# Will this change to a Trainium2 kernel pass its check?

The kernel runs 3 model parts in a row (aimv2, helium, llama1b) on the 8 cores of one Trainium2 chip. It is written with Tile and Bass and kept as a source tree under src/, which a build step joins into one file. The check builds it, runs it in the instruction-level simulator with the race detector on, and compares the outputs with a reference. The source before the change passes.

## The change

~~~diff
--- a/src/aimv2/mlp_up.py
+++ b/src/aimv2/mlp_up.py
@@ -12,10 +12,10 @@
             n = lane.add(lane.engine.tensor_scalar(w[:, i, :], w[:, i, :], g, None, ALU.mult))
         p.at["gained", id(w), i] = n
     lane.over(w)
-def squares(k, p, t):
+def squares(k, p, t, lane):
     x = p.x1R[t]
-    p.at["squared", t] = k.dve.add(k.nc.vector.tensor_tensor(p.sq[t][:], x[:], x[:], ALU.mult))
-    k.dve.over(x, p.sq[t])
+    p.at["squared", t] = lane.add(lane.engine.tensor_tensor(p.sq[t][:], x[:], x[:], ALU.mult))
+    lane.over(x, p.sq[t])
 def products(k, p, t, part):
     nc, i = k.nc, turn_of(t) % 2
     gate, up = k.bank[GATE[i]], k.bank[UP[i]]
--- a/src/aimv2/norm.py
+++ b/src/aimv2/norm.py
@@ -1,32 +1,33 @@
-from src.aimv2.config import EPS, KT, TILES, WIDTH
+from src.aimv2.config import EPS, KT, WIDTH
 from src.common import matmul, norms
 from src.common.arena import wide
 from src.common.types import P
 from src.common.warm import warm
-def run(k, p):
+def pair(k, p, first):
     nc, act, dve, pool, pe = k.nc, k.act, k.dve, k.pool, k.pe
-    squared = [act.add(norms.square_rows(nc, p.h[t][:], p.ssq[t][:], p.x[t][:], WIDTH)) for t in range(TILES)]
-    turned = []
-    def copy_out(lane, copy, t):
-        lane.wait(turned[t])
-        lane.add(copy(p.hT[:, :, t * P : (t + 1) * P], wide(k.bank[t])[:].rearrange("p (k c) -> p k c", k=KT)))
-        lane.over(k.bank[t], p.hT)
-    for t in range(TILES):
-        if t:
-            warm(k, 7, 2)
-        pool.wait(squared[t])
-        n = pool.add(norms.add_eps(nc.gpsimd, p.ssq[t][:], p.ssq[t][:], EPS))
-        pool.wait(n)
-        n = pool.add(norms.inverse_root(k, p.r[t][:], p.ssq[t][:]))
-        pool.over(p.ssq[t])
-        dve.wait(n)
-        n = dve.add(norms.scale_rows(nc, nc.vector, p.h[t][:], p.x[t][:], p.r[t][:]))
-        dve.over(p.x[t], p.r[t])
-        pe.wait(n)
-        out = wide(k.bank[t])[:].rearrange("p (k c) -> p k c", k=KT)
-        turned.append(pe.add(matmul.turn_blocks(nc, out, p.h[t], k.consts.ident, matmul.even_blocks(KT))))
-        pe.over(p.h[t])
-        if t:
-            copy_out(dve, nc.vector.tensor_copy, t - 1)
-    copy_out(act, nc.scalar.copy, TILES - 1)
+    i, tiles = first // 2, (first, first + 1)
+    mean, r = p.ssq[i], p.r[i]
+    a = act.add(norms.square_rows(nc, p.h[first][:], mean[:, 0:1], p.x[first][:], WIDTH))
+    b = dve.add(norms.square_rows_with_eps(nc, p.h[first + 1][:], mean[:, 1:2], p.x[first + 1][:], WIDTH, EPS))
+    dve.wait(a)
+    n = dve.add(norms.add_eps(nc.vector, mean[:, 0:1], mean[:, 0:1], EPS))
+    pool.wait(b, n)
+    n = pool.add(norms.inverse_root(k, r[:], mean[:]))
+    pool.over(mean)
+    dve.wait(n)
+    for j, t in enumerate(tiles):
+        p.at["scaled", t] = dve.add(norms.scale_rows(nc, nc.vector, p.h[t][:], p.x[t][:], r[:, j : j + 1]))
+    dve.over(p.x[first], p.x[first + 1], p.h[first], p.h[first + 1], r)
+def turn(k, p, t, lane):
+    bank = k.bank[t]
+    out = wide(bank)[:].rearrange("p (k c) -> p k c", k=KT)
+    k.pe.wait(p.at["scaled", t])
+    n = k.pe.add(matmul.turn_blocks(k.nc, out, p.h[t], k.consts.ident, matmul.even_blocks(KT)))
+    k.pe.over(p.h[t])
+    warm(k, 7, 1)
+    lane.wait(n)
+    dst = p.hT[:, :, t * P : (t + 1) * P]
+    inst = k.nc.scalar.copy(dst, out) if lane is k.act else k.nc.vector.tensor_copy(dst, out)
+    p.at["turned", t] = lane.add(inst)
+    lane.over(bank, p.hT)
 
--- a/src/aimv2/plan.py
+++ b/src/aimv2/plan.py
@@ -34,8 +34,8 @@
     **per(TILES, "x1s", [P, P], BF16),
     **per(TILES, "ys", [P, P], BF16),
     **per(TILES, "yn", [P, P], BF16),
-    **per(TILES, "ssq", [P, 1], F32),
-    **per(TILES, "r", [P, 1], F32),
+    **per(TILES // 2, "ssq", [P, 2], F32),
+    **per(TILES // 2, "r", [P, 2], F32),
     **per(TILES, "nmax", [P, 1], F32),
     **per(TILES, "rsum", [P, 1], F32),
     **per(TILES, "rinv", [P, 1], F32),
--- a/src/aimv2/qkv.py
+++ b/src/aimv2/qkv.py
@@ -1,16 +1,22 @@
 from src.aimv2.config import KT, SCALE, TILES
 from src.common.types import ACT, ALU, P
 Q, K, V = 4, 5, 6
+def gains(k, p, lane, tiles):
+    for i in tiles:
+        tensor = (p.w1a, p.w1b)[i // 4]
+        w, g = tensor[:, i % 4, :, :], k.consts.gains1[:, i : i + 1]
+        inst = k.nc.scalar.activation(w, w, ACT.Copy, scale=g) if lane is k.act else k.nc.vector.tensor_scalar(w, w, g, None, ALU.mult)
+        p.at["gained", i] = lane.add(inst)
+        lane.over(tensor)
 def products(k, p):
-    nc, dve, pe = k.nc, k.dve, k.pe
+    nc, pe = k.nc, k.pe
     q, kk, v = k.bank[Q], k.bank[K], k.bank[V]
     values = v[:].rearrange("p (t c) -> p t c", t=TILES)
-    k.take(dve, "gains1")
     k.take(pe, Q, K, V)
+    pe.wait(*(p.at["turned", t] for t in range(TILES)))
     for i in range(KT):
         w = (p.w1a, p.w1b)[i // 4][:, i % 4, :, :]
-        n = dve.add(nc.vector.tensor_scalar(w, w, k.consts.gains1[:, i : i + 1], None, ALU.mult))
-        pe.wait(n)
+        pe.wait(p.at["gained", i])
         one = dict(start=i == 0, stop=i == KT - 1)
         p.at["asked"] = pe.add(nc.tensor.matmul(q[:], w[:, 0, :], p.hT[:, i, :], **one))
         p.at["keyed"] = pe.add(nc.tensor.matmul(kk[:], w[:, 1, :], p.hT[:, i, :], **one))
--- a/src/common/core.py
+++ b/src/common/core.py
@@ -11,11 +11,19 @@
         self.consts = Consts(self.arena, self.touched)
         self.stream = Stream(tc)
         self.exchange = None
-        self.held = {}
+        self.held, self.busy = {}, set()
     def take(self, lane, *names):
+        self.wait_for(lane, *names)
+        for name in names:
+            if isinstance(name, int):
+                assert name not in self.busy, f"bank {name} is still in use"
+                self.busy.add(name)
+    def wait_for(self, lane, *names):
+        assert not self.busy & set(names), f"of banks {names} one is still in use"
         lane.wait(*(self.held.get(name) for name in names))
     def give(self, mark, *names):
         for name in names:
             self.held[name] = mark
+            self.busy.discard(name)
         return mark
 
--- a/src/common/norms.py
+++ b/src/common/norms.py
@@ -1,6 +1,8 @@
 from src.common.types import ACT, ALU
 def square_rows(nc, junk, ssq, x, width):
     return nc.scalar.activation(junk, x, ACT.Square, scale=width**-0.5, accum_out=ssq)
+def square_rows_with_eps(nc, junk, mean, x, width, eps):
+    return nc.vector.tensor_tensor_reduce(junk, x, x, 1.0 / width, eps, ALU.mult, ALU.add, mean)
 def add_eps(engine, out, mean, eps):
     return engine.tensor_scalar(out, mean, eps, None, ALU.add)
 def inverse_root(k, r, shifted):
--- a/src/common/warm.py
+++ b/src/common/warm.py
@@ -1,6 +1,6 @@
 def warm(k, number, n):
     nc, bank, zeros = k.nc, k.bank[number], k.consts.blank
-    k.take(k.pe, number, "blank")
+    k.wait_for(k.pe, number, "blank")
     for _ in range(n):
         inst = nc.tensor.matmul(bank[:], zeros[:, 0:128], zeros[:], start=True, stop=True)
     k.pe.add(inst)
--- a/src/helium/loads.py
+++ b/src/helium/loads.py
@@ -1,13 +1,14 @@
 from src.common.types import P
 from src.helium.config import HEADS
-def load_front(k, b, after):
+def load_front(k, b, half, after):
     ins, loads = k.ins, []
-    for w, first in ((b.wqkv, 0), (b.wtwin, 1024)):
-        for c, n, name in ((0, HEADS * P, "helium_w_q"), (HEADS * P, P, "helium_w_k"), (HEADS * P + P, P, "helium_w_v")):
-            src = ins[name][first : first + 1024, :].rearrange("(k p) c -> p k c", p=P)
-            loads.append((w, w[:, :, c : c + n], src))
-    for raw, name in ((b.cosn, "helium_cos"), (b.sinn, "helium_sin")):
-        loads.append((raw, raw[:], ins[name][:, :].rearrange("(t p) c -> p t c", p=P)))
+    w, first = ((b.wqkv, 0), (b.wtwin, 1024))[half]
+    for c, n, name in ((0, HEADS * P, "helium_w_q"), (HEADS * P, P, "helium_w_k"), (HEADS * P + P, P, "helium_w_v")):
+        src = ins[name][first : first + 1024, :].rearrange("(k p) c -> p k c", p=P)
+        loads.append((w, w[:, :, c : c + n], src))
+    if half:
+        for raw, name in ((b.cosn, "helium_cos"), (b.sinn, "helium_sin")):
+            loads.append((raw, raw[:], ins[name][:, :].rearrange("(t p) c -> p t c", p=P)))
     k.stream.load("load_helium", loads, after=after)
 def load_back(k, b, after):
     src = k.ins["helium_w_o"][:, :].rearrange("(k p) c -> p k c", p=P)
--- a/src/schedule.py
+++ b/src/schedule.py
@@ -41,19 +41,26 @@
             play(k, "aimv2", aimv2(k, a, b, c))
             play(k, "helium", helium(k, a, b, c))
 def enter(k, a, b):
+    act, dve = k.act, k.dve
     return [
         (a_loads.load_entry, a),
         (consts.first,),
         CUT,
-        (warm, 7, 19),
-        (a_norm.run, a),
-        (a_loads.load_rest, a),
-        (h_loads.load_front, b, []),
+        (warm, 7, 8),
         (gains.turn, 7, 1),
         CUT,
+        (warm, 7, 7),
+        (a_norm.pair, a, 0), (a_norm.turn, a, 0, dve), (a_norm.turn, a, 1, act),
+        (a_norm.pair, a, 2),
+        (a_loads.load_rest, a),
+        (h_loads.load_front, b, 0, []),
+        (a_norm.turn, a, 2, act), (a_norm.turn, a, 3, dve),
+        (a_qkv.gains, a, act, range(4)), (a_qkv.gains, a, dve, range(4, 8)),
         (a_qkv.products, a),
-        (a_up.gains, a, k.dve, a.wg, range(8)),
+        (a_up.gains, a, dve, a.wg, range(8)), (a_up.gains, a, act, a.wu, range(4)),
         (a_qkv.copies, a),
+        (a_up.gains, a, dve, a.wu, range(4, 8)),
+        CUT,
         (consts.rest,),
         CUT,
     ]
@@ -63,26 +70,24 @@
     on_dve, on_act = (lambda t: (a_att.copy, a, t, k.dve)), (lambda t: (a_att.copy, a, t, k.act))
     o, o_send = a_project.run, a_project.send
     u, sums, roots, act, turn, down, sq = a_up.products, a_up.sums, a_up.roots, a_up.activate, a_up.turn, a_down.run, a_up.squares
-    gain = lambda lane, *tiles: (a_up.gains, a, lane, a.wu, tiles)
     return [
         (s, a, t1), (s, a, t2), (e, a, t1), (s, a, t3), (e, a, t2), (s, a, t0), (w, a, t1), (e, a, t3),
         on_dve(t1), (m, a, t1), (m_send, a, t1), (w, a, t2), (e, a, t0), on_act(t2), (m, a, t2), (m_send, a, t2),
-        (w, a, t3), on_dve(t3), gain(k.act, 0), (m, a, t3), (m_send, a, t3), (w, a, t0), (o, a, t1), (o_send, a, t1),
-        on_dve(t0), gain(k.act, 1), (m, a, t0), (m_send, a, t0), (o, a, t2), (o_send, a, t2),
-        gain(k.act, 2, 3), gain(k.dve, 4, 5, 6, 7),
-        (sq, a, t1), (u, a, t1, 0), (u, a, t1, 1), (sums, a, t1), (roots, a, t1), (act, a, t1),
-        (o, a, t3), (o_send, a, t3), (o, a, t0), (o_send, a, t0),
-        (sq, a, t2), (sums, a, t2), (roots, a, t2),
-        (u, a, t2, 0), (turn, a, t1), (u, a, t2, 1), (act, a, t2), (down, a, t1), (a_down.send, a, t1),
+        (w, a, t3), on_dve(t3), (m, a, t3), (m_send, a, t3), (w, a, t0), (o, a, t1), (o_send, a, t1),
+        on_dve(t0), (m, a, t0), (m_send, a, t0), (o, a, t2), (o_send, a, t2),
+        (warm, 4, 4), (sq, a, t1, k.dve), (u, a, t1, 0), (u, a, t1, 1), (sums, a, t1), (sq, a, t2, k.dve), (roots, a, t1),
+        (o, a, t3), (o_send, a, t3), (o, a, t0), (o_send, a, t0), (act, a, t1),
+        (h_loads.load_front, b, 1, [a.x1s[t0]]),
+        (sq, a, t3, k.pool), (sq, a, t0, k.pool),
+        (u, a, t2, 0), (sums, a, t2), (roots, a, t2), (turn, a, t1), (u, a, t2, 1), (act, a, t2), (down, a, t1), (a_down.send, a, t1),
+        (u, a, t3, 0), (sums, a, t3), (roots, a, t3), (turn, a, t2), (u, a, t3, 1), (act, a, t3), (down, a, t2), (a_down.send, a, t2),
         CUT, (gains.turn, 1, 2), CUT,
+        (a_fold.run, a, t1), (a_fold.send, a, t1), (a_fold.rows, a, t1),
+        (turn, a, t3), (down, a, t3), (a_down.send, a, t3),
         (h_weights.add_up, b, range(4)),
-        (sq, a, t3), (sums, a, t3), (roots, a, t3),
-        (u, a, t3, 0), (turn, a, t2), (u, a, t3, 1), (act, a, t3), (down, a, t2), (a_down.send, a, t2),
-        (a_fold.run, a, t1), (a_fold.send, a, t1), (a_fold.rows, a, t1),
+        (a_fold.run, a, t2), (a_fold.send, a, t2), (a_fold.rows, a, t2),
         (h_weights.add_up, b, range(4, 8)), (h_weights.angles, b),
-        (h_loads.load_back, b, [a.ys[t1]]), (l_loads.load_cache, c, "k", []),
-        (turn, a, t3), (down, a, t3), (a_down.send, a, t3),
-        (a_fold.run, a, t2), (a_fold.send, a, t2), (a_fold.rows, a, t2),
+        (h_loads.load_back, b, [a.ys[t2]]), (l_loads.load_cache, c, "k", []),
     ]
 def helium(k, a, b, c):
     u, act, turn, down, sq, sums, roots = a_up.products, a_up.activate, a_up.turn, a_down.run, a_up.squares, a_up.sums, a_up.roots
@@ -96,9 +101,8 @@
     def mix(t):
         return [(h_att.mix, b, t, 0), (h_att.mix, b, t, 1), (h_att.send, b, t)]
     return [
-        *front(0),
-        (sq, a, t0), (sums, a, t0), (roots, a, t0),
-        (u, a, t0, 0), *rotate(0), (u, a, t0, 1), (act, a, t0),
+        (u, a, t0, 0), (sums, a, t0), (roots, a, t0), (u, a, t0, 1),
+        *front(0), (act, a, t0), *rotate(0),
         (a_fold.run, a, t3), (a_fold.send, a, t3), (a_fold.rows, a, t3),
         (l_loads.load_front, c, [b.qkT]),
         *soften(0), (turn, a, t0), (down, a, t0), (a_down.send, a, t0), *mix(0),
~~~

## Review

The diff reorders src/schedule.py heavily, gives a_up.squares a lane argument and issues a_up.gains, sums and roots at other places. What does src/aimv2/mlp_up.py, the file of these calls, read and wait for in each function, and which banks does it take?

~~~text
$ cat -n src/aimv2/mlp_up.py | sed -n '1,75p'
1	from src.aimv2.config import EPS, GAIN_M, HID, HIDDEN, KT, STAT, turn_of
2	from src.common import matmul, norms
3	from src.common.arena import wide
4	from src.common.types import ACT, ALU, P
5	GATE, UP, TURN = (4, 6), (5, 7), (0, 1)
6	def gains(k, p, lane, w, tiles):
7	    for i in tiles:
8	        g = k.consts.gains1[:, GAIN_M + i : GAIN_M + i + 1]
9	        if lane is k.act:
10	            n = lane.add(k.nc.scalar.activation(w[:, i, :], w[:, i, :], ACT.Copy, scale=g))
11	        else:
12	            n = lane.add(lane.engine.tensor_scalar(w[:, i, :], w[:, i, :], g, None, ALU.mult))
13	        p.at["gained", id(w), i] = n
14	    lane.over(w)
15	def squares(k, p, t):
16	    x = p.x1R[t]
17	    p.at["squared", t] = k.dve.add(k.nc.vector.tensor_tensor(p.sq[t][:], x[:], x[:], ALU.mult))
18	    k.dve.over(x, p.sq[t])
19	def products(k, p, t, part):
20	    nc, i = k.nc, turn_of(t) % 2
21	    gate, up = k.bank[GATE[i]], k.bank[UP[i]]
22	    if part == 0:
23	        k.take(k.pe, GATE[i], UP[i])
24	    for j in range(part * KT // 2, (part + 1) * KT // 2):
25	        one = dict(start=j == 0, stop=j == KT - 1)
26	        k.pe.wait(p.at.get(("gained", id(p.wg), j)), p.at.get(("gained", id(p.wu), j)))
27	        nc.tensor.matmul(gate[:, 0:HIDDEN], p.x1R[t][:, j, :], p.wg[:, j, :], **one)
28	        inst = nc.tensor.matmul(up[:, 0:HIDDEN], p.x1R[t][:, j, :], p.wu[:, j, :], **one)
29	    p.at["multiplied", t] = k.pe.add(inst)
30	    k.pe.over(p.x1R[t], p.wg, p.wu, gate, up)
31	def sums(k, p, t):
32	    number = TURN[turn_of(t) % 2]
33	    bank = k.bank[number]
34	    k.take(k.pe, number)
35	    k.pe.wait(p.at["squared", t])
36	    column = k.consts.stat[:, STAT : STAT + 1]
37	    p.at["summed", t] = k.pe.add(matmul.accumulate(k.nc, bank[:, 0:1], [(p.sq[t][:, j, :], column) for j in range(KT)]))
38	    k.pe.over(p.sq[t], bank)
39	def roots(k, p, t):
40	    nc, number = k.nc, TURN[turn_of(t) % 2]
41	    bank = k.bank[number]
42	    k.dve.wait(p.at["summed", t])
43	    n = k.give(k.dve.add(norms.add_eps(nc.vector, p.mean[t][:], bank[:, 0:1], 4 * EPS)), number)
44	    k.dve.over(bank)
45	    k.pool.wait(n)
46	    n = p.at["rooted", t] = k.pool.add(norms.inverse_root(k, p.rh[t][:], p.mean[t][:]))
47	    k.pool.over(p.mean[t])
48	    k.dve.wait(n)
49	    p.at["halved", t] = k.dve.add(norms.twice_square(nc, p.c[t][:], p.rh[t][:]))
50	    k.dve.over(p.rh[t], p.c[t])
51	def activate(k, p, t):
52	    nc, i = k.nc, turn_of(t) % 2
53	    gate, up = k.bank[GATE[i]], k.bank[UP[i]]
54	    k.take(k.act, ("tanh", i))
55	    k.act.wait(p.at["multiplied", t], p.at["rooted", t])
56	    n = k.act.add(nc.scalar.activation(p.tanh[i][:], gate[:, 0:HIDDEN], ACT.Tanh, scale=p.rh[t][:]))
57	    k.act.over(p.rh[t])
58	    k.take(k.dve, ("gate", i), ("hid", i))
59	    k.dve.wait(n)
60	    n = k.dve.add(nc.vector.scalar_tensor_tensor(p.gate[i][:], p.tanh[i][:], 1.0, gate[:, 0:HIDDEN], ALU.add, ALU.mult))
61	    k.give(n, GATE[i], ("tanh", i))
62	    k.dve.over(gate, p.tanh[i])
63	    k.dve.wait(n, p.at["halved", t])
64	    n = k.dve.add(nc.vector.scalar_tensor_tensor(p.hid[i][:], up[:, 0:HIDDEN], p.c[t][:], p.gate[i][:], ALU.mult, ALU.mult))
65	    p.at["hidden", t] = k.give(n, UP[i], ("gate", i))
66	    k.dve.over(up, p.gate[i], p.c[t], p.hid[i])
67	def turn(k, p, t):
68	    nc, i = k.nc, turn_of(t) % 2
69	    bank = k.bank[TURN[i]]
70	    out = wide(bank)[:, 0 : 3 * P].rearrange("p (j c) -> p j c", j=3)
71	    k.take(k.pe, TURN[i])
72	    k.pe.wait(p.at["hidden", t])
73	    n = k.pe.add(matmul.turn_blocks(nc, out, p.hid[i], k.consts.ident, HID))
74	    k.give(n, ("hid", i))
75	    k.pe.over(p.hid[i])
~~~

Answered: sums takes bank 0 or 1, products takes 4 and 5 or 6 and 7, activate frees GATE and UP, roots frees the sums bank. The diff moves these calls and core.py now asserts on banks in use. In what order did src/schedule.py, from the diff, issue them, and what surrounds them?

~~~text
$ cat -n src/schedule.py | sed -n '1,80p'
1	from contextlib import ExitStack
2	from src.aimv2 import attention as a_att
3	from src.aimv2 import fold as a_fold
4	from src.aimv2 import loads as a_loads
5	from src.aimv2 import mlp_down as a_down
6	from src.aimv2 import mlp_up as a_up
7	from src.aimv2 import norm as a_norm
8	from src.aimv2 import plan as a_plan
9	from src.aimv2 import project as a_project
10	from src.aimv2 import qkv as a_qkv
11	from src.common import arena, consts, exchange, gains
12	from src.common.core import Core
13	from src.common.play import CUT, play
14	from src.common.warm import warm
15	from src.helium import attention as h_att
16	from src.helium import loads as h_loads
17	from src.helium import norm as h_norm
18	from src.helium import plan as h_plan
19	from src.helium import project as h_project
20	from src.helium import qkv as h_qkv
21	from src.helium import weights as h_weights
22	from src.llama1b import cache as l_cache
23	from src.llama1b import enter as l_enter
24	from src.llama1b import loads as l_loads
25	from src.llama1b import mix as l_mix
26	from src.llama1b import plan as l_plan
27	from src.llama1b import project as l_project
28	from src.llama1b import qkv as l_qkv
29	from src.llama1b import scores as l_scores
30	def run(tc, ins, outs):
31	    with ExitStack() as stack:
32	        k = Core(tc, ins, outs, stack)
33	        k.pid = k.nc.gpsimd.partition_id()
34	        a = a_plan.Plan(k.arena)
35	        b = h_plan.Plan(k.arena, a.receive_end)
36	        c = l_plan.Plan(k.arena, b.work_end, b.receive_end)
37	        k.gains = gains.Gains(k.arena, k.consts.end, arena.CONSTS_END)
38	        k.own_slot = (k.nc.vector.partition_id() % 4) * 2
39	        with exchange.opened(tc, a.received + b.received + c.received, 32) as k.exchange, tc.manual_schedule():
40	            play(k, "enter", enter(k, a, b))
41	            play(k, "aimv2", aimv2(k, a, b, c))
42	            play(k, "helium", helium(k, a, b, c))
43	def enter(k, a, b):
44	    return [
45	        (a_loads.load_entry, a),
46	        (consts.first,),
47	        CUT,
48	        (warm, 7, 19),
49	        (a_norm.run, a),
50	        (a_loads.load_rest, a),
51	        (h_loads.load_front, b, []),
52	        (gains.turn, 7, 1),
53	        CUT,
54	        (a_qkv.products, a),
55	        (a_up.gains, a, k.dve, a.wg, range(8)),
56	        (a_qkv.copies, a),
57	        (consts.rest,),
58	        CUT,
59	    ]
60	def aimv2(k, a, b, c):
61	    t1, t2, t3, t0 = 1, 2, 3, 0
62	    s, e, w, m, m_send = a_att.scores, a_att.exponents, a_att.weights, a_att.mix, a_att.send
63	    on_dve, on_act = (lambda t: (a_att.copy, a, t, k.dve)), (lambda t: (a_att.copy, a, t, k.act))
64	    o, o_send = a_project.run, a_project.send
65	    u, sums, roots, act, turn, down, sq = a_up.products, a_up.sums, a_up.roots, a_up.activate, a_up.turn, a_down.run, a_up.squares
66	    gain = lambda lane, *tiles: (a_up.gains, a, lane, a.wu, tiles)
67	    return [
68	        (s, a, t1), (s, a, t2), (e, a, t1), (s, a, t3), (e, a, t2), (s, a, t0), (w, a, t1), (e, a, t3),
69	        on_dve(t1), (m, a, t1), (m_send, a, t1), (w, a, t2), (e, a, t0), on_act(t2), (m, a, t2), (m_send, a, t2),
70	        (w, a, t3), on_dve(t3), gain(k.act, 0), (m, a, t3), (m_send, a, t3), (w, a, t0), (o, a, t1), (o_send, a, t1),
71	        on_dve(t0), gain(k.act, 1), (m, a, t0), (m_send, a, t0), (o, a, t2), (o_send, a, t2),
72	        gain(k.act, 2, 3), gain(k.dve, 4, 5, 6, 7),
73	        (sq, a, t1), (u, a, t1, 0), (u, a, t1, 1), (sums, a, t1), (roots, a, t1), (act, a, t1),
74	        (o, a, t3), (o_send, a, t3), (o, a, t0), (o_send, a, t0),
75	        (sq, a, t2), (sums, a, t2), (roots, a, t2),
76	        (u, a, t2, 0), (turn, a, t1), (u, a, t2, 1), (act, a, t2), (down, a, t1), (a_down.send, a, t1),
77	        CUT, (gains.turn, 1, 2), CUT,
78	        (h_weights.add_up, b, range(4)),
79	        (sq, a, t3), (sums, a, t3), (roots, a, t3),
80	        (u, a, t3, 0), (turn, a, t2), (u, a, t3, 1), (act, a, t3), (down, a, t2), (a_down.send, a, t2),
~~~

Answered: in the old enter gains.turn stands before a CUT and a_qkv.products after it, and dve took "gains1" in products; the diff drops that take and adds asserts on busy banks. Where over src are takes, gives, held names and gains1 used, so that each removed or new wait has its two sides?

~~~text
$ grep -rnE '\.take\(|give\(|gains1|\.held|squares\(|warm\(|\.gains\b' src
src/aimv2/norm.py:16:            warm(k, 7, 2)
src/aimv2/project.py:7:    k.take(k.pe, t)
src/aimv2/project.py:15:    k.give(k.act.add(nc.scalar.copy(p.x1f[t][:], out)), t)
src/aimv2/fold.py:8:    k.take(k.pe, BANK)
src/aimv2/fold.py:13:    k.give(n, BANK)
src/aimv2/fold.py:20:    k.take(k.pe, BANK)
src/aimv2/fold.py:25:    k.give(k.act.add(nc.scalar.copy(p.yn[t][:], out)), BANK)
src/aimv2/attention.py:8:    k.take(k.pe, t)
src/aimv2/attention.py:19:    k.give(n, t)
src/aimv2/attention.py:27:    k.take(k.pe, number)
src/aimv2/attention.py:38:    p.at["copied", t] = k.give(lane.add(inst), number)
src/aimv2/attention.py:43:    k.take(k.pe, number)
src/aimv2/attention.py:48:    k.give(k.act.add(nc.scalar.copy(p.mixs[t][:], bank[:, 0:P])), number)
src/aimv2/mlp_down.py:10:        k.take(k.pe, BANKS[g])
src/aimv2/mlp_down.py:18:        k.give(n, BANKS[g])
src/aimv2/mlp_up.py:8:        g = k.consts.gains1[:, GAIN_M + i : GAIN_M + i + 1]
src/aimv2/mlp_up.py:15:def squares(k, p, t):
src/aimv2/mlp_up.py:23:        k.take(k.pe, GATE[i], UP[i])
src/aimv2/mlp_up.py:34:    k.take(k.pe, number)
src/aimv2/mlp_up.py:43:    n = k.give(k.dve.add(norms.add_eps(nc.vector, p.mean[t][:], bank[:, 0:1], 4 * EPS)), number)
src/aimv2/mlp_up.py:54:    k.take(k.act, ("tanh", i))
src/aimv2/mlp_up.py:58:    k.take(k.dve, ("gate", i), ("hid", i))
src/aimv2/mlp_up.py:61:    k.give(n, GATE[i], ("tanh", i))
src/aimv2/mlp_up.py:65:    p.at["hidden", t] = k.give(n, UP[i], ("gate", i))
src/aimv2/mlp_up.py:71:    k.take(k.pe, TURN[i])
src/aimv2/mlp_up.py:74:    k.give(n, ("hid", i))
src/aimv2/mlp_up.py:78:    p.at["turned", t] = k.give(k.act.add(nc.scalar.copy(p.hidT[t][0:96, 2, :], out[0:96, 2, :])), TURN[i])
src/aimv2/loads.py:7:    first = gains.loads(k, k.gains.first, gains.FIRST)
src/aimv2/loads.py:26:        *gains.loads(k, k.gains.second, gains.SECOND),
src/aimv2/qkv.py:8:    k.take(dve, "gains1")
src/aimv2/qkv.py:9:    k.take(pe, Q, K, V)
src/aimv2/qkv.py:12:        n = dve.add(nc.vector.tensor_scalar(w, w, k.consts.gains1[:, i : i + 1], None, ALU.mult))
src/aimv2/qkv.py:26:    p.at["q"] = k.give(act.add(nc.scalar.activation(p.qT[:], q[:], ACT.Copy, scale=SCALE)), Q)
src/aimv2/qkv.py:29:    p.at["k"] = k.give(dve.add(nc.vector.tensor_copy(p.kT[:], kk[:])), K)
src/aimv2/qkv.py:32:    p.at["v"] = k.give(act.add(nc.scalar.copy(p.v[:], v[:].rearrange("p (t c) -> p t c", t=TILES))), V)
src/schedule.py:37:        k.gains = gains.Gains(k.arena, k.consts.end, arena.CONSTS_END)
src/schedule.py:55:        (a_up.gains, a, k.dve, a.wg, range(8)),
src/schedule.py:66:    gain = lambda lane, *tiles: (a_up.gains, a, lane, a.wu, tiles)
src/common/warm.py:1:def warm(k, number, n):
src/common/warm.py:3:    k.take(k.pe, number, "blank")
(97 lines in all)
~~~

Answered in part: the list stops at src/common/warm.py, so the gives and takes in src/helium are not shown, and gains1 is not shown given. What do the files of src/common hold: take, over, Stream and gains.turn?

~~~text
$ grep -rnE '^class |def |wait|give|take|over\(|CUT|after|queue|dma' src/common
src/common/warm.py:1:def warm(k, number, n):
src/common/warm.py:3:    k.take(k.pe, number, "blank")
src/common/warm.py:7:    k.pe.over(bank)
src/common/arena.py:18:class Arena:
src/common/arena.py:19:    def __init__(self, nc, stack):
src/common/arena.py:25:    def place(self, name, shape, dtype, at, end=SLAB):
src/common/arena.py:33:    def lay(self, places, at, end, prefix=""):
src/common/arena.py:38:def wide(bank):
src/common/gains.py:5:class Gains:
src/common/gains.py:6:    def __init__(self, arena_, at, end):
src/common/gains.py:9:def loads(k, raw, inputs):
src/common/gains.py:15:def turn(k, number, which):
src/common/gains.py:19:    k.take(k.pe, number)
src/common/gains.py:21:    k.pe.over(raw)
src/common/gains.py:22:    k.dve.wait(n)
src/common/gains.py:23:    k.give(k.dve.add(nc.vector.tensor_copy(columns[:], wide(bank)[:, 0:rows])), number, f"gains{which}")
src/common/gains.py:24:    k.dve.over(bank)
src/common/core.py:5:class Core(Lanes):
src/common/core.py:6:    def __init__(self, tc, ins, outs, stack):
src/common/core.py:15:    def take(self, lane, *names):
src/common/core.py:16:        lane.wait(*(self.held.get(name) for name in names))
src/common/core.py:17:    def give(self, mark, *names):
src/common/stream.py:2:class Stream:
src/common/stream.py:3:    def __init__(self, tc):
src/common/stream.py:7:    def load(self, name, loads, queue="sync", after=()):
src/common/stream.py:8:        done, count, engine = {}, {}, getattr(self.nc, queue)
src/common/stream.py:10:            if after:
src/common/stream.py:11:                engine.keepalive_nop([engine.lower_ap(t[:]) for t in after])
src/common/stream.py:12:                done[self.ring[self.next % RING], 16] = [t[:] for t in after]
src/common/stream.py:17:                engine.dma_start(dst, src).then_inc(self.ring[i], 16)
src/common/lanes.py:4:class Mark:
src/common/lanes.py:8:class Lane:
src/common/lanes.py:9:    def __init__(self, tc, engine, name):
src/common/lanes.py:12:    def begin(self, section, done):
src/common/lanes.py:14:    def add(self, inst):
src/common/lanes.py:18:    def wait(self, *marks):
src/common/lanes.py:21:                self.engine.wait_ge(m.lane.sem, m.n)
src/common/lanes.py:22:    def over(self, *tensors):
src/common/lanes.py:24:class Lanes:
src/common/lanes.py:25:    def __init__(self, tc):
(91 lines in all)
~~~

The diff changes ssq and r in src/aimv2/plan.py and loads the helium weights at another place. Where does this file place ssq, r, sq, h, x, x1s, wu, wg and ys in memory?

~~~text
$ cat -n src/aimv2/plan.py | sed -n '1,80p'
1	from src.aimv2.config import HIDDEN, KT, TILES, TOKENS
2	from src.common import arena
3	from src.common.places import Places, per
4	from src.common.types import BF16, CORES, F32, P
5	ENTRY = {
6	    **per(TILES, "x", [P, KT * P], BF16),
7	    **per(TILES, "h", [P, KT * P], BF16),
8	    "hT": ([P, KT, TOKENS], BF16),
9	}
10	SQUARES = per(TILES, "sq", [P, KT, P], BF16)
11	WEIGHTS = {
12	    "w1a": ([P, KT // 2, 3, P], BF16),
13	    "w1b": ([P, KT // 2, 3, P], BF16),
14	    "wo": ([P, KT, P], BF16),
15	    "wg": ([P, KT, HIDDEN], BF16),
16	    "wu": ([P, KT, HIDDEN], BF16),
17	    "wd": ([P, 3, KT * P], BF16),
18	}
19	SOFTMAX = {**per(TILES, "P", [P, TOKENS], BF16), **per(TILES, "PT", [P, TILES, P], BF16)}
20	HEADS = {
21	    "qT": ([P, TOKENS], BF16),
22	    "kT": ([P, TOKENS], BF16),
23	    "v": ([P, TILES, P], BF16),
24	}
25	ROWS = {
26	    **per(2, "tanh", [P, HIDDEN], F32),
27	    **per(2, "gate", [P, HIDDEN], F32),
28	    **per(2, "hid", [P, HIDDEN], BF16),
29	}
30	WORK = {
31	    "xs": ([P, TILES, P], BF16),
32	    **per(TILES, "mixs", [P, P], BF16),
33	    **per(TILES, "x1f", [P, P], F32),
34	    **per(TILES, "x1s", [P, P], BF16),
35	    **per(TILES, "ys", [P, P], BF16),
36	    **per(TILES, "yn", [P, P], BF16),
37	    **per(TILES, "ssq", [P, 1], F32),
38	    **per(TILES, "r", [P, 1], F32),
39	    **per(TILES, "nmax", [P, 1], F32),
40	    **per(TILES, "rsum", [P, 1], F32),
41	    **per(TILES, "rinv", [P, 1], F32),
42	    **per(TILES, "mean", [P, 1], F32),
43	    **per(TILES, "rh", [P, 1], F32),
44	    **per(TILES, "c", [P, 1], F32),
45	}
46	DOWN = {**per(TILES, "dns", [P, KT, P], BF16), **per(TILES, "hidT", [P, 3, P], BF16)}
47	RECEIVE = {
48	    **per(TILES, "mixR", [P, CORES, P], BF16),
49	    **per(TILES, "x1R", [P, CORES, P], BF16),
50	    **per(TILES, "dnR", [P, CORES, P], BF16),
51	    **per(TILES - 1, "zR", [P, CORES, P], BF16),
52	    **per(TILES, "yN", [P, CORES, P], BF16),
53	}
54	class Plan(Places):
55	    def __init__(self, arena_):
56	        super().__init__(arena_, "a_")
57	        self.at = {}
58	        self.lay(ENTRY, arena.ENTRY, arena.ENTRY_END)
59	        self.lay(SQUARES, arena.ENTRY_KEYS, arena.ENTRY_END)
60	        self.lay(WEIGHTS, arena.WEIGHTS1, arena.WEIGHTS1_END)
61	        self.lay(SOFTMAX, arena.SOFTMAX1, arena.HEADS1)
62	        self.lay(HEADS, arena.HEADS1, arena.HIDDEN1)
63	        self.lay(WORK, self.lay(ROWS, arena.HIDDEN1, arena.WORK3), arena.WORK3)
64	        self.lay(DOWN, arena.WORK3, arena.WORK3_END)
65	        self.receive_end = self.receive(RECEIVE, arena.RECEIVE, arena.RECEIVE_END)
~~~

Answered: plan.py lays sq from arena.ENTRY_KEYS to ENTRY_END, in the region of x, h and hT, and wu with the weights. Stream.load names the "after" tiles in a keepalive_nop and in done. The region constants were not shown. How do arena.ENTRY, ENTRY_KEYS and the weight regions in arena.py, named by plan.py, lie in bytes?

~~~text
$ cat -n src/common/arena.py | sed -n '1,45p'
1	from src.common.types import BF16, F32, P
2	SLAB = 206 * 1024
3	BANKS = 8
4	K = 1024
5	ENTRY, ENTRY_KEYS, ENTRY_END = 0, 16 * K, 24 * K
6	WEIGHTS1, WEIGHTS1_END = 24 * K, 49 * K
7	WORK1, WORK1_END = 49 * K, 88 * K
8	SOFTMAX1 = WORK1
9	HEADS1 = WORK1 + 8 * K
10	HIDDEN1 = WORK1 + 12 * K
11	WORK3, WORK3_END = WORK1_END - 11 * K, WORK1_END
12	WEIGHTS2, WEIGHTS2_END = 88 * K, 112 * K
13	TWIN2, TWIN2_END = WEIGHTS2 + 8 * K, WEIGHTS2 + 16 * K
14	WORK2, WORK2_END = 112 * K, 132 * K
15	CONSTS, CONSTS_END = 132 * K, 136 * K
16	RECEIVE, RECEIVE_END = 136 * K, 206 * K
17	assert RECEIVE_END <= SLAB
18	class Arena:
19	    def __init__(self, nc, stack):
20	        self.nc = nc
21	        self.slab = stack.enter_context(nc.sbuf_tensor("slab", [P, SLAB // 2], BF16))
22	        self.base = nc.sbuf_base - SLAB
23	        self.bank = [stack.enter_context(nc.psum_tensor(f"bank{i}", [P, 512], F32)) for i in range(BANKS)]
24	        self.used = {}
25	    def place(self, name, shape, dtype, at, end=SLAB):
26	        size = 2 if dtype == BF16 else 4
27	        for n in shape[1:]:
28	            size *= n
29	        assert at % 64 == 0 and at + size <= end, (name, at, size, end)
30	        tensor = self.nc.alloc_sbuf_tensor_at(name, list(shape), dtype, offset=self.base + at)
31	        self.used[name] = (at, at + size)
32	        return tensor, -(-(at + size) // 64) * 64
33	    def lay(self, places, at, end, prefix=""):
34	        out = {}
35	        for name, (shape, dtype) in places.items():
36	            out[name], at = self.place(prefix + name, shape, dtype, at, end)
37	        return out, at
38	def wide(bank):
39	    return bank.bitcast(BF16)
~~~

Answered: hT, at x and h's end, shares 16 K to 24 K with sq, and ENTRY spans 0 to 24 K with other regions behind. The diff splits load_front for b.wqkv and b.wtwin. Where over src are wtwin, wqkv, cosn, sinn placed, written and read?

~~~text
$ grep -rnE 'wtwin|wqkv|cosn|sinn|ENTRY|TWIN2|WORK2|add_up|x1s' src
src/aimv2/project.py:12:    n = k.dve.add(nc.vector.tensor_copy(p.x1s[t][:], out))
src/aimv2/project.py:13:    k.dve.over(p.x1s[t])
src/aimv2/project.py:18:    k.exchange.gather(p.x1R[t][:], p.x1s[t][:], "R p c -> S p R c")
src/aimv2/plan.py:5:ENTRY = {
src/aimv2/plan.py:34:    **per(TILES, "x1s", [P, P], BF16),
src/aimv2/plan.py:58:        self.lay(ENTRY, arena.ENTRY, arena.ENTRY_END)
src/aimv2/plan.py:59:        self.lay(SQUARES, arena.ENTRY_KEYS, arena.ENTRY_END)
src/schedule.py:78:        (h_weights.add_up, b, range(4)),
src/schedule.py:82:        (h_weights.add_up, b, range(4, 8)), (h_weights.angles, b),
src/common/arena.py:5:ENTRY, ENTRY_KEYS, ENTRY_END = 0, 16 * K, 24 * K
src/common/arena.py:13:TWIN2, TWIN2_END = WEIGHTS2 + 8 * K, WEIGHTS2 + 16 * K
src/common/arena.py:14:WORK2, WORK2_END = 112 * K, 132 * K
src/llama1b/plan.py:10:FRONT_A = {"wqkv0": ([P, FIRST, COLUMNS], BF16)}
src/llama1b/plan.py:11:FRONT_B = {"wqkv1": ([P, KT - FIRST, COLUMNS], BF16)}
src/llama1b/plan.py:13:ANGLES = {"cosn": ([SEQS, 32], BF16), "sinn": ([SEQS, 32], BF16)}
src/llama1b/plan.py:44:        self.lay(CACHE, arena.ENTRY, arena.ENTRY_END)
src/llama1b/plan.py:45:        self.lay(FRONT_A, arena.TWIN2, arena.TWIN2_END)
src/llama1b/plan.py:48:        self.lay(ANGLES, work_at, arena.WORK2_END)
src/llama1b/plan.py:52:        return self.wqkv[0][:, i, :] if i < FIRST else self.wqkv[1][:, i - FIRST, :]
src/llama1b/loads.py:11:        for w, tiles in ((c.wqkv[0], slice(0, FIRST)), (c.wqkv[1], slice(FIRST, KT))):
src/llama1b/loads.py:13:    for raw, name in ((c.cosn, "cos"), (c.sinn, "sin")):
src/llama1b/qkv.py:9:        pool.add(g.tensor_copy(c.cosf[:, i, :], c.cosn[:]))
src/llama1b/qkv.py:10:        pool.add(g.tensor_scalar(c.sinf[:, i, :], c.sinn[:], sign, None, ALU.mult))
src/llama1b/qkv.py:12:    pool.over(c.cosn, c.sinn, c.cosf, c.sinf, c.spread)
src/llama1b/qkv.py:18:    k.pe.over(c.xg, *c.wqkv)
src/helium/plan.py:6:    "wqkv": ([P, KT, COLUMNS], BF16),
src/helium/plan.py:7:    "wtwin": ([P, KT, COLUMNS], BF16),
src/helium/plan.py:11:    "cosn": ([P, TILES, 64], BF16),
src/helium/plan.py:12:    "sinn": ([P, TILES, 64], BF16),
src/helium/plan.py:41:        self.work_end = self.lay(WORK, arena.WORK2, arena.WORK2_END)
src/helium/weights.py:3:def add_up(k, b, tiles):
src/helium/weights.py:7:        n = k.act.add(k.nc.scalar.activation(b.wtwin[:, i, :], b.wtwin[:, i, :], ACT.Copy, scale=high))
src/helium/weights.py:10:            b.wqkv[:, i, :], b.wqkv[:, i, :], low, b.wtwin[:, i, :], ALU.mult, ALU.add))
src/helium/weights.py:11:    k.dve.over(b.wqkv, b.wtwin)
src/helium/weights.py:14:    for wide, raw in ((b.cosf, b.cosn), (b.sinf, b.sinn)):
src/helium/weights.py:17:    k.pool.over(b.cosn, b.sinn, b.cosf, b.sinf)
src/helium/loads.py:5:    for w, first in ((b.wqkv, 0), (b.wtwin, 1024)):
src/helium/loads.py:9:    for raw, name in ((b.cosn, "helium_cos"), (b.sinn, "helium_sin")):
src/helium/qkv.py:15:        inst = matmul.accumulate(nc, raw[:, h * P : (h + 1) * P], [(b.wqkv[:, j, h * P : (h + 1) * P], z[:, j, :]) for j in range(KT)])
src/helium/qkv.py:16:    b.at["valued", t] = n = k.pe.add(matmul.accumulate(nc, raw[:, N * P :], [(z[:, j, :], b.wqkv[:, j, N * P :]) for j in range(KT)]))
(41 lines in all)
~~~

Answered: wtwin, cosn and sinn go to add_up and angles in src/helium/weights.py; no take for them is shown. The changed code waits on marks, and CUTs stand between some of its calls. What do Lane.begin, add, wait and over do in the file lanes.py from the earlier list?

~~~text
$ cat -n src/common/lanes.py | sed -n '1,45p'
1	from contextlib import contextmanager
2	from dataclasses import dataclass
3	@dataclass(frozen=True)
4	class Mark:
5	    lane: "Lane"
6	    section: int
7	    n: int
8	class Lane:
9	    def __init__(self, tc, engine, name):
10	        self.engine, self.sem = engine, tc.alloc_semaphore(name)
11	        self.n, self.section, self.done = 0, 0, None
12	    def begin(self, section, done):
13	        self.n, self.section, self.done = 0, section, done
14	    def add(self, inst):
15	        inst.then_inc(self.sem, 1)
16	        self.n += 1
17	        return Mark(self, self.section, self.n)
18	    def wait(self, *marks):
19	        for m in marks:
20	            if m is not None and m.section == self.section:
21	                self.engine.wait_ge(m.lane.sem, m.n)
22	    def over(self, *tensors):
23	        self.done.setdefault((self.sem, self.n), []).extend(t[:] for t in tensors)
24	class Lanes:
25	    def __init__(self, tc):
26	        nc = tc.nc
27	        self.tc, self.sections = tc, 0
28	        self.touched = {}
29	        self.pe = Lane(tc, nc.tensor, "pe")
30	        self.act = Lane(tc, nc.scalar, "act")
31	        self.dve = Lane(tc, nc.vector, "dve")
32	        self.pool = Lane(tc, nc.gpsimd, "pool")
33	        self.all = (self.pe, self.act, self.dve, self.pool)
34	    @contextmanager
35	    def section(self, name):
36	        self.sections += 1
37	        self.touched.clear()
38	        done = {}
39	        for lane in self.all:
40	            lane.begin(self.sections, done)
41	        with self.tc.tile_critical(name=name, done=done):
42	            yield
43	            for lane in self.all:
44	                if lane.n:
45	                    lane.over(*self.touched.values())
~~~

Answered: Lane.wait drops marks of another section, and each section is a critical block with done marks per tile. Which calls share a section, and what happens to loads and sends issued between compute calls, as the diff's new CUT positions suggest? The file play.py was imported by schedule.py.

~~~text
$ cat -n src/common/play.py | sed -n '1,60p'
1	CUT = "cut"
2	OUTSIDE = ("send", "store", "load")
3	def play(k, name, steps):
4	    inside, count = [], 0
5	    def flush():
6	        nonlocal count
7	        if inside:
8	            with k.section(f"{name}{count}"):
9	                for fn, *args in inside:
10	                    fn(k, *args)
11	            inside.clear()
12	            count += 1
13	    for step in steps:
14	        if step == CUT:
15	            flush()
16	        elif step[0].__name__.split("__")[-1].startswith(OUTSIDE):
17	            flush()
18	            step[0](k, *step[1:])
19	        else:
20	            inside.append(step)
21	    flush()
~~~

Answered: a send or load ends the section, so marks do not cross it; the tiles named in over go into done. Since core.py gets busy asserts, moving front(0) between products t0 and activate t0 may collide on a bank. Which banks does each take in src/helium name?

~~~text
$ grep -rnE 'BANKS? *=|^[A-Z, ]+ = .*[0-9]|bank\[.*\]|number =|k\.take\(k?\.?pe|def turn_of|return .*index' src/helium
src/helium/norm.py:4:BANK = (0, 1)
src/helium/norm.py:11:    number = BANK[t % 2]
src/helium/norm.py:12:    bank, column = k.bank[number], k.consts.stat[:, STAT : STAT + 1]
src/helium/norm.py:13:    k.take(k.pe, number)
src/helium/norm.py:15:    n = k.pe.add(matmul.accumulate(k.nc, bank[:, 0:1], [(b.sq[t % 2][:, j, :], column) for j in range(KT)]))
src/helium/norm.py:19:    nc, bank = k.nc, k.bank[BANK[t % 2]]
src/helium/norm.py:21:    n = k.give(k.dve.add(norms.add_eps(nc.vector, b.mean[t][:], bank[:, 0:1], EPS)), BANK[t % 2])
src/helium/norm.py:31:    nc, number = k.nc, BANK[t % 2]
src/helium/norm.py:32:    bank = k.bank[number]
src/helium/norm.py:33:    k.take(k.pe, number)
src/helium/norm.py:37:        inst = nc.tensor.matmul(bank[:, i * P : (i + 1) * P], twice, b.diag[t][:], start=True, stop=True)
src/helium/norm.py:41:    n = k.act.add(nc.scalar.copy(b.table[t][:], bank[:, 0 : 2 * P].rearrange("p (i c) -> p i c", i=2)))
src/helium/config.py:1:TOKENS, HEAD, HEADS = 384, 128, 2
src/helium/config.py:2:TILES = TOKENS // 128
src/helium/config.py:3:KT = 8
src/helium/config.py:4:OUT = 256
src/helium/config.py:6:COLUMNS = 512
src/helium/config.py:7:EPS = 1e-06
src/helium/config.py:8:SCALE = 0.088388348
src/helium/config.py:9:GAIN = 0
src/helium/config.py:10:STAT = 1
src/helium/project.py:4:BANK = 2
src/helium/project.py:9:    nc, out = k.nc, k.bank[BANK][:, 0:OUT]
src/helium/project.py:10:    k.take(k.pe, BANK)
src/helium/project.py:19:    k.act.over(k.bank[BANK], b.ys[t])
src/helium/plan.py:29:SOFTMAX = {**per(3, "P", [P, TILES * P], BF16), **per(3, "PT", [P, TILES, P], BF16)}
src/helium/plan.py:30:SQUARES = per(2, "sq", [P, KT, P], BF16)
src/helium/plan.py:31:ROTARY = {"turnA": ([P, 3, P], F32), "turnB": ([P, 3, P], F32)}
src/helium/attention.py:5:SCORES, TURN = ((4, 5), (6, 7)), (0, 1)
src/helium/attention.py:10:    bank, weights_, nmax = k.bank[number], b.P[slot(t, h)], b.nmax[i]
src/helium/attention.py:11:    k.take(k.pe, number)
src/helium/attention.py:13:    nc.tensor.matmul(bank[:, 0:keys], b.qkT[:, h, t * P : keys], b.qkT[:, HEADS, 0:keys], start=True, stop=False)
src/helium/attention.py:14:    n = k.pe.add(nc.tensor.matmul(bank[:, t * P : keys], k.consts.ident[:], k.consts.causal[:], start=False, stop=True))
src/helium/attention.py:17:    n = k.dve.add(softmax.negated_max(nc, nmax[:], bank[:, 0:keys]))
src/helium/attention.py:20:    b.at["powered", i] = n = k.act.add(softmax.exponents(nc, weights_[:, 0:keys], bank[:, 0:keys], nmax[:], b.rsum[i][:]))
src/helium/attention.py:25:    bank, weights_, turned = k.bank[number], b.P[slot(t, h)], b.PT[slot(t, h)]
src/helium/attention.py:29:    k.take(k.pe, number)
src/helium/attention.py:41:    bank, turned = k.bank[number], b.PT[slot(t, h)]
src/helium/attention.py:42:    k.take(k.pe, number)
src/helium/attention.py:44:    n = k.pe.add(matmul.accumulate(nc, bank[:, 0:P], [(b.v[:, j, :], turned[:, j, :]) for j in range(t + 1)]))
(52 lines in all)
~~~

Answered in part: src/helium/norm.py takes banks 0 and 1, attention 4 to 7 and 0, 1, project 2; the banks of src/helium/qkv.py are not shown. Which calls does front(0) make in src/schedule.py, and which banks are busy between products t0 and activate t0?

~~~text
$ cat -n src/schedule.py | sed -n '80,135p'
80	        (u, a, t3, 0), (turn, a, t2), (u, a, t3, 1), (act, a, t3), (down, a, t2), (a_down.send, a, t2),
81	        (a_fold.run, a, t1), (a_fold.send, a, t1), (a_fold.rows, a, t1),
82	        (h_weights.add_up, b, range(4, 8)), (h_weights.angles, b),
83	        (h_loads.load_back, b, [a.ys[t1]]), (l_loads.load_cache, c, "k", []),
84	        (turn, a, t3), (down, a, t3), (a_down.send, a, t3),
85	        (a_fold.run, a, t2), (a_fold.send, a, t2), (a_fold.rows, a, t2),
86	    ]
87	def helium(k, a, b, c):
88	    u, act, turn, down, sq, sums, roots = a_up.products, a_up.activate, a_up.turn, a_down.run, a_up.squares, a_up.sums, a_up.roots
89	    t0, t3 = 0, 3
90	    def front(t):
91	        return [(h_qkv.products, a, b, t), (h_norm.squares, a, b, t), (h_norm.sums, b, t), (h_norm.roots, b, t)]
92	    def rotate(t):
93	        return [(h_qkv.swap, b, t), (h_norm.tables, b, t), (h_qkv.values, b, t), (h_qkv.rotate, b, t), (h_project.own_columns, a, b, t)]
94	    def soften(t):
95	        return [(h_att.scores, b, t, 0), (h_att.scores, b, t, 1), (h_att.weights, b, t, 0), (h_att.weights, b, t, 1)]
96	    def mix(t):
97	        return [(h_att.mix, b, t, 0), (h_att.mix, b, t, 1), (h_att.send, b, t)]
98	    return [
99	        *front(0),
100	        (sq, a, t0), (sums, a, t0), (roots, a, t0),
101	        (u, a, t0, 0), *rotate(0), (u, a, t0, 1), (act, a, t0),
102	        (a_fold.run, a, t3), (a_fold.send, a, t3), (a_fold.rows, a, t3),
103	        (l_loads.load_front, c, [b.qkT]),
104	        *soften(0), (turn, a, t0), (down, a, t0), (a_down.send, a, t0), *mix(0),
105	        *front(1), (l_qkv.tables, c), *rotate(1),
106	        (l_loads.load_cache, c, "v", [b.mixs[0]]), (l_loads.load_back, c, []),
107	        *l_cache.steps(k, c)[:2], *soften(1), *l_cache.steps(k, c)[2:],
108	        (h_project.run, b, 0), (l_enter.pick, b, c), (l_enter.send, c), *mix(1),
109	        *front(2),
110	        (l_enter.gain, c), (l_enter.sums, c), (l_enter.roots, c), (l_qkv.products, c), *rotate(2),
111	        (l_qkv.rotate, c), (l_scores.spread, c),
112	        *soften(2), (l_scores.scores, c), *mix(2), (l_scores.weights, c),
113	        (h_project.run, b, 1), (h_project.send_all, b, 1),
114	        (l_mix.turn, c), (l_mix.values, c), (l_mix.lift, c), (l_mix.send, c),
115	        (a_fold.run, a, t0), (a_fold.rows, a, t0),
116	        (h_project.run, b, 2), (h_project.send_all, b, 2),
117	        (a_fold.send_rows, a, 1, 2, 3, 0), (h_project.send, b, 0),
118	        (l_project.run, b, c), (l_project.send, c),
119	        (a_fold.store, a, 1, 2, 3, 0), (h_project.store, b, 0),
120	        (h_project.store_all, b, 1), (h_project.store_all, b, 2),
121	        (l_project.store, c),
122	    ]
~~~

Answered: front(0) runs products, squares, sums, roots; with 6 and 7 likely busy. Its product bank stays unread. Memory of b.sq against a.c and a.rh stays unread too. From the norms.py hunk: in which order does tensor_tensor_reduce take scale and start value?

~~~text
$ grep -rnE 'tensor_tensor_reduce|tensor_tensor_scan.*accum|ttr_|TensorTensorReduce' lib/concourse
(library or docs, not printed)
~~~

Not answered: the lines were not printed. That, the bank give in src/helium/project.py, the Helium product bank and the Helium plan stay open. Does the check still accept the changed kernel?

## Verdict

1. The change pairs the entry norms, moves gains and squares among lanes, reorders MLP steps, splits the Helium load and asserts on busy banks.
2. Marks: lanes.py:18-21 drops marks of other sections; play.py:16-18 ends a section at each send or load. Tiles named in over carry those orders. The new squares and gains name sq, x and w.
3. In pair, DVE waits for ACT, Pool for both sums, DVE for Pool before scaling. The mean is ordered.
4. The dropped take of gains1: gains.turn stands in an earlier section both before and after the change, so the mark would be dropped anyway. That Tile orders the read is likely, not read.
5. Banks: roots frees the sums bank (mlp_up.py:43) before each later project or turn; activate frees gate and up (61, 65) before the next pair. The squares of t0 are issued in aimv2 and its sums and roots in helium, all before front(0), whose norm takes 0 or 1.
6. The sends of x1 for tiles 3 and 0 precede the Pool squares that need them, so no cycle shows.
7. Open: the argument order of tensor_tensor_reduce, the bank of Helium's products, Helium tiles over a.rh and a.c, gives in files not opened, the semaphore ring of stream.py. The heaviest is a busy-bank assert in helium. Old code held gate and up of tile 0 through rotate(0), so a clash is unlikely; passes is likely.

Forecast: passes.

## The check

~~~text
tile_stack_aimv2_helium_llama1b.py: 43 modules, 1465 lines
Relative error of output 0 in the simulator: 4.038e-03
Relative error of output 1 in the simulator: 6.257e-03
Relative error of output 2 in the simulator: 7.531e-03
1 passed
~~~

## What the pass rests on

The check answered: the changed kernel passes. In the diff of src/aimv2/qkv.py the gain multiplications moved to ACT and DVE ahead of products, with the turns of tiles 2 and 3, gains and products after the same load_front call and so in one section. Does the wait per gained tile carry the order?

In src/aimv2/qkv.py products waits on p.at["gained", i] before PE reads tile i of w1a or w1b, which gains scales in place on ACT for 0 to 3 and on DVE for 4 to 7. The remaining waits on p.at["turned", t] name copies that ACT and DVE issue before these gains, so they do not cover them. Gains and products share one section, and no other mark that products waits for covers these accesses. Without the wait the PE read and the scaling write of the same weights are unordered, and the race detector should stop the run with a data race.

~~~diff
--- a/src/aimv2/qkv.py
+++ b/src/aimv2/qkv.py
@@ -16,7 +16,6 @@
     pe.wait(*(p.at["turned", t] for t in range(TILES)))
     for i in range(KT):
         w = (p.w1a, p.w1b)[i // 4][:, i % 4, :, :]
-        pe.wait(p.at["gained", i])
         one = dict(start=i == 0, stop=i == KT - 1)
         p.at["asked"] = pe.add(nc.tensor.matmul(q[:], w[:, 0, :], p.hT[:, i, :], **one))
         p.at["keyed"] = pe.add(nc.tensor.matmul(kk[:], w[:, 1, :], p.hT[:, i, :], **one))
~~~

Data race: the race detector should report a RaceCondition in the section with products of src/aimv2/qkv.py, between a PE matmul reading w1a or w1b and the ACT or DVE instruction that scales it.

~~~text
tile_stack_aimv2_helium_llama1b.py: 43 modules, 1464 lines
E   concourse.bass_interp.WorkerRaceCondition: Worker process crashed during simulation: 1 (exit code 1), 2 (exit code 1), 3 (exit code 1), 4 (exit code 1), 5 (exit code 1), 6 (exit code 1), 7 (exit code 1), 8 (exit code 1)
E   Worker 1 raised bass_rust.RaceCondition: Single-core race (core 0)
E   READ(timed_kernel/a_w1a_123) without proper synchronization with prior op WRITE(timed_kernel/a_w1a_123) which is Activation instruction #7, but this READ is only synchronized with Activation instructions through #6.
E   Prior Instruction I-498 : ACT Activation wait:S[pe]>=2 out=[dt.bfloat16@timed_kernel/a_w1a_123_set:[[1536, 128], [1, 384]]] in=[dt.bfloat16@timed_kernel/a_w1a_123_set:[[1536, 128], [1, 384]], 0, dt.float32@timed_kernel/gains1_106_set:[[16, 128], [1, 1]], 0] func=ActivationFunctionType.Copy  update:S[act]++1 layer=timed_kernel
E   Current Instruction I-508 :  PE Matmult wait:S[act]>=2 out=[dt.float32@bank4_set:[[512, 128], [1, 512]]] in=[dt.bfloat16@timed_kernel/a_hT_118_set:[[4096, 128], [1, 512]], dt.bfloat16@timed_kernel/a_w1a_123_set:[[1536, 128], [1, 128]]] start_tensor_calc=True stop_tensor_calc=False tile_size=(128, 128) tile_position=(0, 0)  update:S[pe]++1 layer=timed_kernel
E   Prior WRITE AP: PhysicalAccessPattern(ap=[[1536, 128], [1, 384]], offset=0, dtype=dt.bfloat16, dynamic_ap_info=None, memref='timed_kernel/a_w1a_123', memsetref='timed_kernel/a_w1a_123_set', shape_register=None, bass_ap=None)
E   Current READ AP: PhysicalAccessPattern(ap=[[1536, 128], [1, 128]], offset=0, dtype=dt.bfloat16, dynamic_ap_info=None, memref='timed_kernel/a_w1a_123', memsetref='timed_kernel/a_w1a_123_set', shape_register=None, bass_ap=None)
E   Shadow view of prior WRITE:142
E   Shadow view of current READ:147
E   Prior Instruction Traceback:
E     File "test_sim_stack_aimv2_helium_llama1b.py", line 1161, in test_tile_stack_aimv2_helium_llama1b
E       _rtest()
E     File "test_sim_stack_aimv2_helium_llama1b.py", line 867, in test_tile_stack_aimv2_helium_llama1b
E       _ret = tile_stack_aimv2_helium_llama1b_kernel(tc, ins, outs)
E     File "src/main.py:14, in tile_stack_aimv2_helium_llama1b_kernel
E       schedule__run(tc, ins, outs)
E     File "src/schedule.py:40, in schedule__run
E       common_play__play(k, "enter", schedule__enter(k, a, b))
E     File "src/common/play.py:15, in common_play__play
E       flush()
E     File "src/common/play.py:10, in flush
E       fn(k, *args)
E     File "src/aimv2/qkv.py:8, in aimv2_qkv__gains
E       inst = k.nc.scalar.activation(w, w, common_types__ACT.Copy, scale=g) if lane is k.act else k.nc.vector.tensor_scalar(w, w, g, None, common_types__ALU.mult)
E   Current Instruction Traceback:
E     File "test_sim_stack_aimv2_helium_llama1b.py", line 1161, in test_tile_stack_aimv2_helium_llama1b
E       _rtest()
E     File "test_sim_stack_aimv2_helium_llama1b.py", line 867, in test_tile_stack_aimv2_helium_llama1b
E       _ret = tile_stack_aimv2_helium_llama1b_kernel(tc, ins, outs)
E     File "src/main.py:14, in tile_stack_aimv2_helium_llama1b_kernel
E       schedule__run(tc, ins, outs)
E     File "src/schedule.py:40, in schedule__run
E       common_play__play(k, "enter", schedule__enter(k, a, b))
E     File "src/common/play.py:15, in common_play__play
E       flush()
E     File "src/common/play.py:10, in flush
E       fn(k, *args)
E     File "src/aimv2/qkv.py:20, in aimv2_qkv__products
E       p.at["asked"] = pe.add(nc.tensor.matmul(q[:], w[:, 0, :], p.hT[:, i, :], **one))
E   caused by RuntimeError: in instruction I-508: OpDebugInfo(OpDebugInfoData { op_name: None, tensorizer_id: None, filename: Some("tile_stack_aimv2_helium_llama1b.py"), lineno: Some(688), bass_funcname: Some("aimv2_qkv__products"), kernel_name: Some("test_tile_stack_aimv2_helium_llama1b:timed_kernel"), 
E   (The other workers' errors are in this exception's `raised`, and on stderr.)
1 failed
~~~

## Why

In src/aimv2/qkv.py, gains scales tiles 0 to 3, in w1a, on ACT and tiles 4 to 7, in w1b, on DVE, and products makes PE wait on p.at["gained", i] before its matmuls read tile i. The changed kernel passed with that wait. Without it, worker 1 raised RaceCondition: the PE matmul I-508 read w1a, which I-498, Activation instruction 7, writes, while PE was synchronized with ACT only through 6. The run shows the order for w1a; it does not isolate w1b, the pairing of the norms, the moved squares, the bank asserts or the split Helium load. In these runs, the in-place scaling of the QKV weights held where PE waited for each tile's scaling mark before reading it, and raced where that wait was gone.

Read before the verdict: src/aimv2/mlp_up.py:1-75, src/schedule.py:1-80, src/aimv2/plan.py:1-80, src/common/arena.py:1-45, src/common/lanes.py:1-45, src/common/play.py:1-60, src/schedule.py:80-135.
